# Will this change to a Trainium2 kernel pass its check?

The kernel runs 3 model parts in a row (ast, sdxl, stablelm) on the 8 cores of one Trainium2 chip. It is written with Tile and Bass and kept as a source tree under src/, which a build step joins into one file. The check builds it, runs it in the instruction-level simulator with the race detector on, and compares the outputs with a reference. The source before the change passes.

## The change

~~~diff
--- a/src/ast/layer.py
+++ b/src/ast/layer.py
@@ -16,7 +16,7 @@
         x = p.x_in if i == 0 else p.x
         qkv(k, p, i, x, pieces, warm)
         p.ones = zero_row(k, p.Q)
-        attend(k, p, HEADS, window=(22, 31)[i], filler=constants if i == 1 else None)
+        attend(k, p, HEADS, window=(22, 31)[i], before=constants if i == 1 else None)
         if i == 1:
             sdxl.load_wide(k, ("b_o",))
         pieces = out(k, p, i)
--- a/src/common/attend.py
+++ b/src/common/attend.py
@@ -1,7 +1,7 @@
 from src.common.dims import ACTF, ALU, AXIS, BF16, HEAD, P, SCALE, UNIT
 from src.common.heads import mix_plan
 V_COLS = HEAD + 2
-def attend(k, p, heads, window, filler=None, gelu_next=True):
+def attend(k, p, heads, window, before=None, after=None):
     ex, nc = k.exchange, k.nc
     att = Attention(k, heads, p)
     k.stream.window(window, p.got["v"])
@@ -11,14 +11,16 @@
         ex.send("mix", mix_plan(heads, u, p.mixT, p.mix_in))
     ready_qk = [p.got["k"], p.got["q"], (k.pool, p.ones), (k.act, k.act.at)]
     ex.sent("mix").wait(nc.scalar, ex.sent("mix").at)
-    if filler:
-        filler()
-    k.warm(3 if filler else 10, k.arena.banks[7])
+    if before:
+        before()
+    k.warm(3 if before else 10, k.arena.banks[7])
     att.run(ready_qk, [p.got["v"]], after_unit)
     p.got["mix"] = ex.got("mix", 8 * heads.slots)
-    if gelu_next:
+    if after:
+        after()
+    else:
         nc.scalar.preload_act_table(ACTF.Gelu_apprx_tanh)
-    k.warm(8, k.arena.banks[5])
+        k.warm(8, k.arena.banks[5])
 class Attention:
     def __init__(self, k, heads, p):
         self.k, self.h = k, heads
--- a/src/sdxl/cross_attention.py
+++ b/src/sdxl/cross_attention.py
@@ -10,10 +10,8 @@
     nc, cols = k.nc, p.cols
     sources = [(p.x[:, a:z], tally, mark) for a, z, tally, mark in pieces]
     g, b = (lambda c: cols.get("g_c", c)), (lambda c: cols.get("b_c", c))
-    filler = lambda: memory.keys_values(k, p)
-    ready = layer_norm(k, p.x, sources, EPS, CHUNKS, g, b, k.arena.banks[6:8], on_act=3, filler=filler)
-    memory.send(k, p)
-    for tally, mark in ready:
+    filler = lambda: k.warm(10, k.arena.banks[5])
+    for tally, mark in layer_norm(k, p.x, sources, EPS, CHUNKS, g, b, k.arena.banks[6:8], on_act=3, filler=filler):
         tally.wait(nc.tensor, mark)
     for half, bank in enumerate(k.arena.banks[0:2]):
         w = k.stream.use(f"sdxl_cq{half}")
@@ -109,7 +107,6 @@
     k.pool.wait(nc.tensor, k.pool.at)
     queries(k, p, pieces)
     tally, mark = p.got["memory"]
-    k.stream.window(39, (tally, mark))
     tally.wait(nc.tensor, mark)
     spread = memory.spread_values(k, p)
     k.exchange.sent("mix").wait(nc.vector, k.exchange.sent("mix").at)
--- a/src/sdxl/layer.py
+++ b/src/sdxl/layer.py
@@ -11,7 +11,7 @@
     qkv(k, p, y0, pieces)
     p.ones = zero_row(k, p.Q)
     gather()
-    attend(k, p, HEADS, window=66, gelu_next=False)
+    attend(k, p, HEADS, window=58, before=lambda: memory.keys(k, p), after=lambda: memory.values(k, p))
     p.load_wide(k, ("b_co", "b_down"))
     memory.clear_q2(k, p)
     return out(k, p, y0)
--- a/src/sdxl/memory.py
+++ b/src/sdxl/memory.py
@@ -29,11 +29,8 @@
         k.act.tick(nc.scalar.copy(dst, out.rearrange("p (c m) -> p c m", c=8)))
         bank.give(k.act)
     p.memT_mark = k.act.at
-def keys_values(k, p):
+def keys(k, p):
     turn(k, p)
-    keys(k, p)
-    values(k, p)
-def keys(k, p):
     nc, bank = k.nc, k.arena.banks[4]
     w = k.stream.use("sdxl_ck")
     k.act.wait(nc.tensor, p.memT_mark)
@@ -60,9 +57,7 @@
     k.pe.wait(nc.scalar, m)
     k.act.tick(nc.scalar.copy(p.v_own[:], bank.ap[:, :OWN_KV]))
     bank.give(k.act)
-    p.v_own_mark = k.act.at
-def send(k, p):
-    k.act.wait(k.nc.gpsimd, p.v_own_mark)
+    k.act.wait(nc.gpsimd, k.act.at)
     k.exchange.send("memory", lambda me, to: key_moves(p, me) + value_moves(p, me))
     p.got["memory"] = k.exchange.got("memory", 8)
 def cuts(start, count, *steps):
--- a/src/sdxl/self_attention.py
+++ b/src/sdxl/self_attention.py
@@ -17,7 +17,7 @@
     )
     pieces = pieces + [(0, WIDTH - WRAP, *pieces[-1][2:])]
     share(k, p, norm, y0, pieces, lambda: k.warm(10, k.arena.banks[5]), buffer=p.h_pair, blocks=WRAP // 128)
-    k.stream.window(13, p.got["pair_a"])
+    k.stream.window(23, p.got["pair_a"])
     k.warm(9, k.arena.banks[5])
     for tally, mark in [*p.h_ready, p.got["pair_a"]]:
         tally.wait(k.nc.tensor, mark)
@@ -30,7 +30,7 @@
     k.dve.tick(nc.vector.tensor_tensor(p.xb[:, :WRAP], y0[:, :], bias[:, :WRAP], op=ALU.add))
     m = k.dve.tick(nc.vector.tensor_tensor(p.xb[:, WRAP:], y0[:, : WIDTH - WRAP], bias[:, WRAP:], op=ALU.add))
     tally, mark = p.got["mix"]
-    k.stream.window(26, (tally, mark))
+    k.stream.window(65, (tally, mark), p.got["memory"])
     tally.wait(nc.tensor, mark)
     ex.sent("y0").wait(nc.vector, ex.sent("y0").at)
     return project(k, p, "sdxl_o", p.mix_in, CHUNKS, PIECES, k.arena.banks[0:4], m)
~~~

## Review

The diff moves the memory send and the keys and values from queries in src/sdxl/cross_attention.py into attend. What do the functions turn, keys, values and send in src/sdxl/memory.py read, write, wait for and give back?

~~~text
$ cat -n src/sdxl/memory.py | sed -n '1,80p'
1	from src.common.dims import BF16, HEAD, P
2	from src.sdxl.config import CHUNKS, MEM, MEM_CHUNKS, OWN_KV
3	def constants(k, p):
4	    nc = k.nc
5	    def pool(emit):
6	        k.pool.wait(nc.gpsimd, k.pool.at)
7	        k.pool.tick(emit())
8	    pool(lambda: nc.gpsimd.memset(p.Vc[:, :, HEAD], 1.0))
9	    pool(lambda: nc.gpsimd.memset(p.nmcT[:], 0.0))
10	    pool(lambda: nc.gpsimd.tensor_copy(p.onehot[:], k.ident[:, 0:4].unsqueeze(2).to_broadcast([P, 4, P])))
11	def clear_q2(k, p):
12	    nc = k.nc
13	    k.pe.wait(nc.gpsimd, k.pe.at)
14	    for side, rows in ((0, slice(HEAD, P)), (1, slice(0, HEAD))):
15	        k.pool.wait(nc.gpsimd, k.pool.at)
16	        k.pool.tick(nc.gpsimd.memset(p.q2[rows, :, side, :], 0.0))
17	def turn(k, p):
18	    nc, banks = k.nc, k.arena.banks
19	    k.loaded("mem", nc.tensor)
20	    for h in range(2):
21	        bank = banks[4 + h]
22	        bank.claim(nc.tensor)
23	        out = bank.ap.bitcast(BF16)
24	        for j in range(8):
25	            c = 8 * h + j
26	            ins = nc.tensor.transpose(out[:, j * P : (j + 1) * P], p.mem[:, c * P : (c + 1) * P], k.ident[:])
27	        k.pe.wait(nc.scalar, k.pe.tick(ins))
28	        dst = p.memT[:, 8 * h : 8 * h + 8, :]
29	        k.act.tick(nc.scalar.copy(dst, out.rearrange("p (c m) -> p c m", c=8)))
30	        bank.give(k.act)
31	    p.memT_mark = k.act.at
32	def keys_values(k, p):
33	    turn(k, p)
34	    keys(k, p)
35	    values(k, p)
36	def keys(k, p):
37	    nc, bank = k.nc, k.arena.banks[4]
38	    w = k.stream.use("sdxl_ck")
39	    k.act.wait(nc.tensor, p.memT_mark)
40	    bank.claim(nc.tensor)
41	    for rows, col in ((P, 0), (OWN_KV - P, P)):
42	        for c in range(MEM_CHUNKS):
43	            ins = nc.tensor.matmul(
44	                bank.ap[:rows, col : col + MEM], lhsT=w[:, c, col : col + rows], rhs=p.memT[:, c, :], start=c == 0, stop=c == MEM_CHUNKS - 1
45	            )
46	    m = k.pe.tick(ins)
47	    k.stream.release("sdxl_ck", m)
48	    k.pe.wait(nc.scalar, m)
49	    k.act.tick(nc.scalar.copy(p.k_own[:, 0, :], bank.ap[:, :MEM]))
50	    k.act.tick(nc.scalar.copy(p.k_own[: OWN_KV - P, 1, :], bank.ap[: OWN_KV - P, MEM : 2 * MEM]))
51	    bank.give(k.act)
52	def values(k, p):
53	    nc, bank = k.nc, k.arena.banks[5]
54	    w = k.stream.use("sdxl_cv")
55	    bank.claim(nc.tensor)
56	    for c in range(MEM_CHUNKS):
57	        ins = nc.tensor.matmul(bank.ap[:, :OWN_KV], lhsT=p.memT[:, c, :], rhs=w[:, c, :], start=c == 0, stop=c == MEM_CHUNKS - 1)
58	    m = k.pe.tick(ins)
59	    k.stream.release("sdxl_cv", m)
60	    k.pe.wait(nc.scalar, m)
61	    k.act.tick(nc.scalar.copy(p.v_own[:], bank.ap[:, :OWN_KV]))
62	    bank.give(k.act)
63	    p.v_own_mark = k.act.at
64	def send(k, p):
65	    k.act.wait(k.nc.gpsimd, p.v_own_mark)
66	    k.exchange.send("memory", lambda me, to: key_moves(p, me) + value_moves(p, me))
67	    p.got["memory"] = k.exchange.got("memory", 8)
68	def cuts(start, count, *steps):
69	    edges = {0, count}
70	    for origin, step in steps:
71	        edges |= {e for e in range(1, count) if (start + e - origin) % step == 0}
72	    edges = sorted(edges)
73	    return [(a, b - a) for a, b in zip(edges, edges[1:])]
74	def key_moves(p, me):
75	    out, first = [], OWN_KV * me
76	    for s, n in cuts(first, OWN_KV, (0, P), (first, P)):
77	        g = first + s
78	        out.append((p.k_own[s % P : s % P + n, s // P, :], p.KTc[g % P : g % P + n, g // P, :]))
79	    return out
80	def value_moves(p, me):
~~~

In src/sdxl/memory.py, turn and keys use banks 4 and 5, keys reads sdxl_ck, values reads sdxl_cv with bank 5, and send writes KTc and more on all cores. Which banks does attend (src/common/attend.py) hold around its before and after hooks, and when does it send mix?

~~~text
$ cat -n src/common/attend.py | sed -n '1,80p'
1	from src.common.dims import ACTF, ALU, AXIS, BF16, HEAD, P, SCALE, UNIT
2	from src.common.heads import mix_plan
3	V_COLS = HEAD + 2
4	def attend(k, p, heads, window, filler=None, gelu_next=True):
5	    ex, nc = k.exchange, k.nc
6	    att = Attention(k, heads, p)
7	    k.stream.window(window, p.got["v"])
8	    def after_unit(u):
9	        ex.drain("k", "q", "v")
10	        k.act.wait(nc.gpsimd, k.act.at)
11	        ex.send("mix", mix_plan(heads, u, p.mixT, p.mix_in))
12	    ready_qk = [p.got["k"], p.got["q"], (k.pool, p.ones), (k.act, k.act.at)]
13	    ex.sent("mix").wait(nc.scalar, ex.sent("mix").at)
14	    if filler:
15	        filler()
16	    k.warm(3 if filler else 10, k.arena.banks[7])
17	    att.run(ready_qk, [p.got["v"]], after_unit)
18	    p.got["mix"] = ex.got("mix", 8 * heads.slots)
19	    if gelu_next:
20	        nc.scalar.preload_act_table(ACTF.Gelu_apprx_tanh)
21	    k.warm(8, k.arena.banks[5])
22	class Attention:
23	    def __init__(self, k, heads, p):
24	        self.k, self.h = k, heads
25	        self.Q, self.K, self.V, self.mixT, self.PT, self.mixn = p.Q, p.K, p.V, p.mixT, p.PT, p.mixn
26	        b = k.arena.banks
27	        self.s_banks, self.t_banks, self.a_bank, self.r_bank = b[0:2], [b[2:4], b[4:6]], b[6], b[7]
28	        self.nm2, self.nmb, self.recs = p.maxima
29	        self.row_marks, self.t_marks, self.norm_marks = {}, {}, {}
30	    def run(self, ready_qk, ready_v, after_unit):
31	        nc = self.k.nc
32	        self.ready_v, self.after_unit = ready_v, after_unit
33	        for tally, mark in ready_qk:
34	            tally.wait(nc.tensor, mark)
35	        last = len(self.h.units) - 1
36	        steps = [(u, tb, half) for u in range(last + 1) for tb in range(3) for half in range(2)]
37	        def scores(n, warm=0):
38	            for s in steps[:n]:
39	                self.score(*s)
40	                self.k.warm(warm, self.a_bank, P)
41	            del steps[:n]
42	        scores(6, warm=1)
43	        self.row(0)
44	        scores(2)
45	        lag = None
46	        for u in range(last + 1):
47	            for j in range(3):
48	                self.probs(u, j)
49	                scores(1 if (u, j) > (0, 0) else 2)
50	                if lag is not None:
51	                    self.values(*lag)
52	                lag = (u, j)
53	                if j == 1 and u < last:
54	                    self.row(u + 1)
55	                if j == 2 and u > 0:
56	                    self.turn(u - 1)
57	                scores(1)
58	        self.values(*lag)
59	        self.turn(last)
60	    def score(self, u, tb, half):
61	        k, nc = self.k, self.k.nc
62	        slot, q0, _ = self.h.units[u]
63	        bank = self.s_banks[half]
64	        bank.claim(nc.tensor)
65	        q = self.Q[:, q0 + tb * P : q0 + (tb + 1) * P]
66	        m = k.pe.tick(nc.tensor.matmul(bank.ap[:, :UNIT], lhsT=q, rhs=self.K[:, slot, half * UNIT : (half + 1) * UNIT], start=True, stop=True))
67	        k.pe.wait(nc.vector, m)
68	        k.dve.tick(nc.vector.tensor_reduce(self.nm2[:, u % 2, tb, half : half + 1], bank.ap[:, :UNIT], axis=AXIS.X, op=ALU.max, negate=True))
69	        bank.give(k.dve)
70	        if (tb, half) == (2, 1):
71	            k.dve.wait(nc.vector, k.dve.at)
72	            if u >= 2:
73	                k.pe.wait(nc.vector, self.row_marks[u - 2][0])
74	            nm = self.nm2[:, u % 2]
75	            k.dve.tick(nc.vector.tensor_tensor(self.nmb[:, u % 2, 0:3], nm[:, :, 0], nm[:, :, 1], op=ALU.min))
76	            self.row_marks[u] = [None, k.dve.at]
77	    def row(self, u):
78	        k, nc = self.k, self.k.nc
79	        _, q0, _ = self.h.units[u]
80	        k.dve.wait(nc.tensor, self.row_marks[u][1])
~~~

In src/common/attend.py attention takes banks 0 to 7, the score bank is claimed and given, and after runs once att.run is emitted. Open: memT, mem, k_own, v_own and KTc may now share bytes with attention tiles. Where does src place and use these tiles, and which windows exist in src/sdxl/self_attention.py?

~~~text
$ grep -rnE 'memT|k_own|v_own|KTc|Vc\b|vc_in|nmcT|p\.mem\b|"mem"|"memory"|\.window\(|PT\b|mixn|def stage|h_pair|spread_values' src
src/sdxl/self_attention.py:19:    share(k, p, norm, y0, pieces, lambda: k.warm(10, k.arena.banks[5]), buffer=p.h_pair, blocks=WRAP // 128)
src/sdxl/self_attention.py:20:    k.stream.window(13, p.got["pair_a"])
src/sdxl/self_attention.py:33:    k.stream.window(26, (tally, mark))
src/sdxl/mlp.py:15:        lands_on=("q", "k", "v", "mix", "memory"),
src/sdxl/mlp.py:32:    k.stream.window(17, (k.pe, k.pe.at))
src/sdxl/mlp.py:68:    k.stream.window(9, *got.values())
src/sdxl/plan.py:1:from src.common.arena import KEPT, KEPT_PLAN, SHARED, SHARED_PLAN
src/sdxl/plan.py:32:        self.h_pair, self.h_pair_read = a.shared("sdxl_hT", [P, 2, CHUNKS, OWN], BF16), None
src/sdxl/plan.py:35:        self.Q, self.K, self.V, self.PT, self.mixn, self.mix_in = ast.Q, ast.K, ast.V, ast.PT, ast.mixn, ast.mix_in
src/sdxl/plan.py:38:        self.mem = a.shared("mem", [MEM, MEM_CHUNKS * P], BF16)
src/sdxl/plan.py:39:        self.memT = a.shared("memT", [P, MEM_CHUNKS, MEM], BF16)
src/sdxl/plan.py:40:        self.k_own = a.kept("kvc", [P, 2, MEM], BF16, tag="k_own")
src/sdxl/plan.py:41:        self.v_own = a.put("v_own", [MEM, OWN_KV], BF16, KEPT + KEPT_PLAN["kvc"][0] + 512)
src/sdxl/plan.py:42:        self.KTc = a.shared("KTc", [P, CHUNKS, MEM], BF16)
src/sdxl/plan.py:44:        self.Vc = a.shared("Vc", [MEM, 2 * CHUNKS, HEAD + 2], BF16)
src/sdxl/plan.py:48:        self.nmcT = a.kept("nmcT", [P, 3, 2 * OWN], BF16)
src/sdxl/plan.py:61:        return Columns(k, "sdxl", KEPT + KEPT_PLAN["cols"][0] + 480, parts, SHARED + SHARED_PLAN["scratch"][0] + 256)
src/sdxl/plan.py:64:            Side("mem", lambda: k.side("mem", self.mem[:], k.ins["sdxl_mem"][:, :]), 4096),
src/sdxl/memory.py:8:    pool(lambda: nc.gpsimd.memset(p.Vc[:, :, HEAD], 1.0))
src/sdxl/memory.py:9:    pool(lambda: nc.gpsimd.memset(p.nmcT[:], 0.0))
src/sdxl/memory.py:19:    k.loaded("mem", nc.tensor)
src/sdxl/memory.py:26:            ins = nc.tensor.transpose(out[:, j * P : (j + 1) * P], p.mem[:, c * P : (c + 1) * P], k.ident[:])
src/sdxl/memory.py:28:        dst = p.memT[:, 8 * h : 8 * h + 8, :]
src/sdxl/memory.py:31:    p.memT_mark = k.act.at
src/sdxl/memory.py:39:    k.act.wait(nc.tensor, p.memT_mark)
src/sdxl/memory.py:44:                bank.ap[:rows, col : col + MEM], lhsT=w[:, c, col : col + rows], rhs=p.memT[:, c, :], start=c == 0, stop=c == MEM_CHUNKS - 1
src/sdxl/memory.py:49:    k.act.tick(nc.scalar.copy(p.k_own[:, 0, :], bank.ap[:, :MEM]))
src/sdxl/memory.py:50:    k.act.tick(nc.scalar.copy(p.k_own[: OWN_KV - P, 1, :], bank.ap[: OWN_KV - P, MEM : 2 * MEM]))
src/sdxl/memory.py:57:        ins = nc.tensor.matmul(bank.ap[:, :OWN_KV], lhsT=p.memT[:, c, :], rhs=w[:, c, :], start=c == 0, stop=c == MEM_CHUNKS - 1)
src/sdxl/memory.py:61:    k.act.tick(nc.scalar.copy(p.v_own[:], bank.ap[:, :OWN_KV]))
src/sdxl/memory.py:63:    p.v_own_mark = k.act.at
src/sdxl/memory.py:65:    k.act.wait(k.nc.gpsimd, p.v_own_mark)
src/sdxl/memory.py:66:    k.exchange.send("memory", lambda me, to: key_moves(p, me) + value_moves(p, me))
src/sdxl/memory.py:67:    p.got["memory"] = k.exchange.got("memory", 8)
src/sdxl/memory.py:78:        out.append((p.k_own[s % P : s % P + n, s // P, :], p.KTc[g % P : g % P + n, g // P, :]))
src/sdxl/memory.py:81:    return [(p.v_own[:], p.Vs[:, OWN_KV * me : OWN_KV * (me + 1)])]
src/sdxl/memory.py:82:def spread_values(k, p):
src/sdxl/memory.py:83:    tally, mark = p.got["memory"]
src/sdxl/memory.py:85:    return k.dve.tick(k.nc.vector.tensor_copy(p.Vc[:, :, :HEAD], p.Vs[:].rearrange("m (h e) -> m h e", e=HEAD)))
src/sdxl/cross_attention.py:38:        ins = nc.tensor.matmul(bank.ap[:OWN, j * MEM : (j + 1) * MEM], lhsT=p.q2[:, pair, side, :], rhs=p.KTc[:, pair, :], start=True, stop=True)
(90 lines in all)
~~~

The grep placed mem, memT, k_own, v_own and KTc in src/sdxl/plan.py:38-42 and showed two windows of src/sdxl/self_attention.py at lines 20 and 33; value_moves writes p.Vs. What does plan.py alias, where is Vs, and which loads does it declare?

~~~text
$ cat -n src/sdxl/plan.py | sed -n '1,76p'
1	from src.common.arena import KEPT, KEPT_PLAN, SHARED, SHARED_PLAN
2	from src.common.consts import Columns
3	from src.common.dims import BF16, F32, HEAD, OWN, P, UNIT
4	from src.common.stream import Entry, HalfEntry, Side, rows
5	from src.common.tally import Slot
6	from src.sdxl.config import CHUNKS, HEADS, MEM, MEM_CHUNKS, OWN_BLOCKS, OWN_KV, WIDTH
7	COLUMN_KEYS = ("g_a", "b_a", "g_c", "b_c", "g_m", "b_m", "b_gate", "b_up")
8	WIDE_KEYS = ("b_o", "b_co", "b_down")
9	def halves(k, key):
10	    w = k.ins[f"sdxl_w_{key}"]
11	    return [Entry(f"sdxl_{key}{i}", rows(w, 0, CHUNKS, 640 * i, 640), CHUNKS, 640) for i in range(2)]
12	def memory_weights(k):
13	    return [Entry(f"sdxl_{key}", rows(k.ins[f"sdxl_w_{key}"], 0, MEM_CHUNKS), MEM_CHUNKS, OWN_KV) for key in ("ck", "cv")]
14	def weights(k):
15	    out = [HalfEntry(f"sdxl_{key}", k.ins[f"sdxl_w_{key}"], CHUNKS, HEADS) for key in ("k", "q", "v")]
16	    for key in ("o", "cq", "co"):
17	        out += halves(k, key)
18	    for i in range(2):
19	        for key in ("gate", "up"):
20	            out.append(Entry(f"sdxl_{key}{i}", rows(k.ins[f"sdxl_w_{key}"], 0, CHUNKS, 640 * i, 640), CHUNKS, 640))
21	    out += [Entry(f"sdxl_down{i}", rows(k.ins["sdxl_w_down"], 5 * i, 5), 5, WIDTH) for i in range(2)]
22	    return out
23	class Plan:
24	    def __init__(self, k, ast):
25	        a = k.arena
26	        self.got = ast.got
27	        self.cols = self.columns(k)
28	        self.x = a.kept("x", [OWN, WIDTH], F32, tag="sdxl_x")
29	        self.xb = a.kept("xb", [OWN, WIDTH], F32, tag="sdxl_xb")
30	        self.y1 = a.kept("x", [OWN, WIDTH], BF16, tag="sdxl_y1")
31	        self.wide = a.kept("wide", [OWN, len(WIDE_KEYS), WIDTH], BF16, tag="sdxl_wide")
32	        self.h_pair, self.h_pair_read = a.shared("sdxl_hT", [P, 2, CHUNKS, OWN], BF16), None
33	        self.qT, self.kT = (a.shared(n, [P, CHUNKS // 2, 2 * OWN], BF16, tag=f"sdxl_{n}") for n in ("qT", "kT"))
34	        self.v = a.shared("v", [OWN, 2, WIDTH // 2], BF16, tag="sdxl_v")
35	        self.Q, self.K, self.V, self.PT, self.mixn, self.mix_in = ast.Q, ast.K, ast.V, ast.PT, ast.mixn, ast.mix_in
36	        self.maxima = ast.maxima
37	        self.mixT = a.shared("mixT", [P, 3 * UNIT], BF16, tag="sdxl_mixT")
38	        self.mem = a.shared("mem", [MEM, MEM_CHUNKS * P], BF16)
39	        self.memT = a.shared("memT", [P, MEM_CHUNKS, MEM], BF16)
40	        self.k_own = a.kept("kvc", [P, 2, MEM], BF16, tag="k_own")
41	        self.v_own = a.put("v_own", [MEM, OWN_KV], BF16, KEPT + KEPT_PLAN["kvc"][0] + 512)
42	        self.KTc = a.shared("KTc", [P, CHUNKS, MEM], BF16)
43	        self.Vs = a.shared("Vs", [MEM, WIDTH], BF16)
44	        self.Vc = a.shared("Vc", [MEM, 2 * CHUNKS, HEAD + 2], BF16)
45	        self.onehot = a.kept("onehot", [P, 4, P], BF16)
46	        self.q2 = a.shared("q2", [P, CHUNKS, 2, OWN], BF16)
47	        self.nmc = a.kept("nmc", [OWN, 2 * CHUNKS], BF16)
48	        self.nmcT = a.kept("nmcT", [P, 3, 2 * OWN], BF16)
49	        self.PTc = a.shared("PTc", [P, 2 * CHUNKS, OWN], BF16)
50	        self.mix_tok = a.shared("mix_tok", [OWN, 2 * CHUNKS, HEAD], BF16)
51	        self.rec = a.kept("stats", [OWN, 2 * CHUNKS], F32, tag="sdxl_rec")
52	        self.hT_all = a.shared("hT_all", [P, 4, CHUNKS, OWN], BF16)
53	        self.acts = [Slot(a.shared(f"act{i}", [P, UNIT], BF16)[:]) for i in range(2)]
54	        self.hid = a.shared("hid", [P, OWN_BLOCKS, 4 * OWN], BF16)
55	        self.part = a.shared("sdxl_part", [P, 3, WIDTH], BF16)
56	        self.sums_in = a.shared("sums_in", [OWN, 4, WIDTH], BF16)
57	    def wide_of(self, key):
58	        return self.wide[:, WIDE_KEYS.index(key), :]
59	    def columns(self, k):
60	        parts = [(key, k.ins[f"sdxl_{key}"][:]) for key in COLUMN_KEYS]
61	        return Columns(k, "sdxl", KEPT + KEPT_PLAN["cols"][0] + 480, parts, SHARED + SHARED_PLAN["scratch"][0] + 256)
62	    def memory_items(self, k):
63	        return [
64	            Side("mem", lambda: k.side("mem", self.mem[:], k.ins["sdxl_mem"][:, :]), 4096),
65	            *memory_weights(k),
66	        ]
67	    def load_wide(self, k, keys):
68	        k.dve.wait(k.nc.sync, k.dve.at)
69	        for key in keys:
70	            k.side(f"sdxl_{key}", self.wide_of(key), k.ins[f"sdxl_{key}"][:].partition_broadcast(OWN))
~~~

The tile names of src/sdxl/plan.py:1 come from src/common/arena.py, by the import of KEPT_PLAN and SHARED_PLAN shown by the grep. Which offsets and sizes do mem, memT, KTc, kvc, sdxl_hT and the attention tiles get there, and which of them overlap?

~~~text
$ cat -n src/common/arena.py | sed -n '1,80p'
1	from src.common.dims import BANK, BF16, F32, P
2	from src.common.tally import Slot
3	RING = 91 * 1024
4	KEPT = RING
5	KEPT_PLAN = dict(
6	    ident=(0, 256),
7	    cols=(256, 1024),
8	    wide=(1280, 9216),
9	    x=(10496, 5120),
10	    xb=(15616, 5120),
11	    xn=(20736, 2560),
12	    hT=(23296, 1920),
13	    mix_in=(25216, 1920),
14	    stats=(27136, 192),
15	    small=(27328, 64),
16	    nm2=(27392, 64),
17	    nmb=(27456, 64),
18	    recs=(27520, 64),
19	    onehot=(27584, 1024),
20	    nmc=(28608, 64),
21	    nmcT=(28672, 1152),
22	    kvc=(29824, 832),
23	    lm_tables=(30656, 512),
24	    lm_cos=(31168, 672),
25	    lm_sin=(31840, 672),
26	    lm_masks=(32512, 512),
27	    idle=(33024, 1024),
28	    lm_shift=(34048, 32),
29	    lm_bias=(34080, 32),
30	)
31	KEPT_BYTES = 34112
32	SHARED = KEPT + KEPT_BYTES
33	SHARED_PLAN = dict(
34	    qT=(0, 1920),
35	    kT=(1920, 1920),
36	    v=(3840, 2560),
37	    Q=(6400, 3840),
38	    K=(10240, 4608),
39	    V=(14848, 3840),
40	    PT0=(18688, 4608),
41	    PT1=(23296, 4608),
42	    mixT=(27904, 2304),
43	    mixn0=(30208, 384),
44	    mixn1=(30592, 384),
45	    scratch=(30976, 2304),
46	    KTc=(33280, 2560),
47	    Vs=(18688, 2560),
48	    Vc=(35840, 3840),
49	    sdxl_hT=(57600, 3840),
50	    mem=(62208, 4096),
51	    memT=(49920, 4096),
52	    q2=(21760, 3840),
53	    PTc=(39680, 3840),
54	    mix_tok=(27904, 2560),
55	    hT_all=(49920, 7680),
56	    sdxl_part=(21760, 7680),
57	    ast_hT=(39680, 2304),
58	    ast_hid=(41984, 4608),
59	    ast_part=(46592, 1536),
60	    ast_sums=(48128, 1536),
61	    sums_in=(39680, 10240),
62	    hid=(57600, 7680),
63	    act0=(65280, 768),
64	    act1=(66048, 768),
65	    lm_hT=(0, 7680),
66	    lm_xres=(12288, 1536),
67	    lm_mix_all=(13824, 10240),
68	    lm_q=(24064, 1344),
69	    lm_k=(25408, 1344),
70	    lm_t0=(26752, 1344),
71	    lm_t1=(28096, 1344),
72	    lm_spun0=(29440, 1344),
73	    lm_spun1=(30784, 1344),
74	    lm_Q=(32128, 2688),
75	    lm_K=(34816, 2688),
76	    lm_PT0=(37504, 1920),
77	    lm_PT1=(39424, 1920),
78	    lm_V=(41344, 1600),
79	    lm_mix=(42944, 1536),
80	    lm_mixT=(44480, 1280),
~~~

src/sdxl/plan.py:43 puts Vs in shared memory; arena.py:40 and 47 give Vs bytes 18688 to 21248 and PT0 18688 to 23296, so Vs lies within PT0. mem at 62208, memT at 49920 and KTc at 33280 lie clear of Q to mixn1. Which units of attention read or write PT0, in src/common/attend.py?

~~~text
$ cat -n src/common/attend.py | sed -n '77,150p'
77	    def row(self, u):
78	        k, nc = self.k, self.k.nc
79	        _, q0, _ = self.h.units[u]
80	        k.dve.wait(nc.tensor, self.row_marks[u][1])
81	        self.r_bank.claim(nc.tensor)
82	        out = self.r_bank.ap[HEAD : HEAD + 1]
83	        for tb in range(3):
84	            ins = nc.tensor.matmul(out[:, tb * P : (tb + 1) * P], lhsT=self.nmb[:, u % 2, tb : tb + 1], rhs=k.ident[:], start=True, stop=True)
85	        m = self.row_marks[u][0] = k.pe.tick(ins)
86	        k.pe.wait(nc.scalar, m)
87	        self.row_marks[u][1] = k.act.tick(nc.scalar.copy(self.Q[HEAD : HEAD + 1, q0 : q0 + UNIT], out[:, :UNIT]))
88	        self.r_bank.give(k.act)
89	    def probs(self, u, j):
90	        k, nc = self.k, self.k.nc
91	        slot, q0, _ = self.h.units[u]
92	        if j == 0:
93	            k.act.wait(nc.tensor, self.row_marks[u][1])
94	        pair = self.t_banks[(3 * u + j) % 2]
95	        for i, bank in enumerate(pair):
96	            bank.claim(nc.tensor)
97	            keys = self.K[:, slot, (2 * j + i) * P : (2 * j + i + 1) * P]
98	            ins = nc.tensor.matmul(bank.ap[:, :UNIT], lhsT=keys, rhs=self.Q[:, q0 : q0 + UNIT], start=True, stop=True)
99	        k.pe.wait(nc.scalar, k.pe.tick(ins))
100	        first = 2 + 2 * ((3 * u + j) % 2)
101	        src = k.arena.psum[:, first : first + 2, :UNIT]
102	        pt = self.PT[u % 2]
103	        if j == 0:
104	            pt.claim(nc.scalar)
105	        self.t_marks[u, j] = k.act.tick(nc.scalar.activation(pt.ap[:, 2 * j : 2 * j + 2, :], src, ACTF.Exp, scale=SCALE))
106	        for bank in pair:
107	            bank.give(k.act)
108	    def values(self, u, j):
109	        k, nc = self.k, self.k.nc
110	        slot, _, _ = self.h.units[u]
111	        if (u, j) == (0, 0):
112	            for tally, mark in self.ready_v:
113	                tally.wait(nc.tensor, mark)
114	        if j == 0:
115	            self.a_bank.claim(nc.tensor)
116	        k.act.wait(nc.tensor, self.t_marks[u, j])
117	        pt, n = self.PT[u % 2], HEAD + 1
118	        for c in (2 * j, 2 * j + 1):
119	            v = self.V[:, c, V_COLS * slot : V_COLS * slot + n]
120	            for tb in range(3):
121	                ins = nc.tensor.matmul(
122	                    self.a_bank.ap[:, tb * n : (tb + 1) * n],
123	                    lhsT=pt.ap[:, c, tb * P : (tb + 1) * P],
124	                    rhs=v,
125	                    start=(c, tb) == (0, 0),
126	                    stop=c == 5,
127	                    skip_group_check=True,
128	                )
129	        if j < 2:
130	            return
131	        k.pe.wait(nc.vector, k.pe.tick(ins))
132	        pt.give(k.pe)
133	        sums = self.a_bank.ap[:, : 3 * n].rearrange("t (b n) -> t b n", b=3)
134	        rec = self.recs[:, u % 2, 0:3]
135	        k.dve.wait(nc.vector, k.dve.tick(nc.vector.reciprocal(rec, sums[:, :, HEAD])))
136	        mixn = self.mixn[u % 2]
137	        mixn.claim(nc.vector)
138	        k.dve.tick(nc.vector.tensor_tensor(mixn.ap, sums[:, :, :HEAD], rec.unsqueeze(2).to_broadcast([P, 3, HEAD]), op=ALU.mult))
139	        self.a_bank.give(k.dve)
140	        self.norm_marks[u] = k.dve.at
141	    def turn(self, u):
142	        k, nc = self.k, self.k.nc
143	        slot, q0, _ = self.h.units[u]
144	        rows = self.h.mix_rows(slot)
145	        k.dve.wait(nc.tensor, self.norm_marks[u])
146	        self.r_bank.claim(nc.tensor)
147	        out, mixn = self.r_bank.ap.bitcast(BF16)[rows], self.mixn[u % 2]
148	        for tb in range(3):
149	            ins = nc.tensor.transpose(out[:, tb * P : (tb + 1) * P], mixn.ap[:, tb, :], k.ident[:])
150	        k.pe.wait(nc.scalar, k.pe.tick(ins))
~~~

Vs and PT0 share bytes, so a peer's memory send may reach a core that is still in attention. Where does src define the exchange's send, got, sent and drain?

~~~text
$ grep -rnE 'class Exchange|class Heads|HEADS =|units|def (send|got|sent|drain|ready|open|wait|window|release|use|got|claim|give|warm|mix_plan|gather|prime|feed|add)\b|lands_on|ex\.(ready|open)|exchange\.(ready|open|send)|ex\.send|memory_items' src
src/sdxl/config.py:9:HEADS = Heads(full=2, runs=(((0, 8), (16, 2)), ((8, 8), (18, 2))))
src/sdxl/layer.py:20:def gather(k, p, y1_all):
src/sdxl/layer.py:22:    k.exchange.send("y1", lambda me, to: [(p.y1[:, :], y1_all[me * OWN : (me + 1) * OWN, :])] if to == 0 else [])
src/sdxl/mlp.py:15:        lands_on=("q", "k", "v", "mix", "memory"),
src/sdxl/mlp.py:62:    k.exchange.send("sums", lambda me, to: moves, distances=(slot,), ends=lambda d: f"sums{d}")
src/sdxl/plan.py:62:    def memory_items(self, k):
src/sdxl/memory.py:64:def send(k, p):
src/sdxl/memory.py:66:    k.exchange.send("memory", lambda me, to: key_moves(p, me) + value_moves(p, me))
src/sdxl/cross_attention.py:117:    def warm(n):
src/schedule.py:35:        def warm():
src/schedule.py:67:    return a.items(k) + weights[:at] + s.memory_items(k) + weights[at:] + lm_plan.weights(k)
src/common/core.py:23:    def warm(self, n, bank, cols=512):
src/common/stream.py:29:    def add(self, items):
src/common/stream.py:34:    def use(self, name, eng=None):
src/common/stream.py:42:    def release(self, name, mark=None):
src/common/stream.py:44:    def window(self, kilobytes, *after):
src/common/mlp.py:4:    def __init__(self, chunks, eps, gain, shift, on_act, groups, lands_on=(), **layer_norm):
src/common/mlp.py:6:        self.groups, self.lands_on, self.layer_norm = groups, lands_on, layer_norm
src/common/mlp.py:24:    if c.lands_on:
src/common/mlp.py:25:        ex.drain(*c.lands_on)
src/common/mlp.py:29:    ex.send(c.groups[-1][1], to_slot, distances=list(names), ends=lambda d: names[d])
src/common/tally.py:13:    def wait(self, eng, mark):
src/common/tally.py:21:    def claim(self, eng):
src/common/tally.py:25:    def give(self, tally, mark=None):
src/common/exchange.py:6:class Exchange:
src/common/exchange.py:14:    def sent(self, name):
src/common/exchange.py:18:    def send(self, name, plan, distances=range(CORES), ends=None):
src/common/exchange.py:68:    def got(self, name, senders):
src/common/exchange.py:70:    def drain(self, *names):
src/common/attend.py:11:        ex.send("mix", mix_plan(heads, u, p.mixT, p.mix_in))
src/common/attend.py:35:        last = len(self.h.units) - 1
src/common/attend.py:62:        slot, q0, _ = self.h.units[u]
src/common/attend.py:79:        _, q0, _ = self.h.units[u]
src/common/attend.py:91:        slot, q0, _ = self.h.units[u]
src/common/attend.py:110:        slot, _, _ = self.h.units[u]
src/common/attend.py:143:        slot, q0, _ = self.h.units[u]
src/common/qkv.py:15:        k.exchange.send(name, plan)
src/common/qkv.py:46:    k.exchange.send("v", v_plan(s.heads, p.v, p.V))
src/common/heads.py:2:class Heads:
src/common/heads.py:8:        self.units = [(f, 2 * f * UNIT + h * UNIT, range(4 * h, 4 * h + 4)) for f in range(full) for h in (0, 1)]
(52 lines in all)
~~~

In attend.py:102-132, unit u uses PT[u % 2]: exp on nc.scalar writes it, tensor reads it, and give waits on no peer. The grep found send, sent, got and drain in src/common/exchange.py. Does send (line 18) wait for any sign from the receiving core?

~~~text
$ cat -n src/common/exchange.py | sed -n '1,80p'
1	from concourse import bass
2	from src.common.chip import ARMS, ENGINES, FAR, NEAR, place_of, rank_of
3	from src.common.dims import CORES
4	from src.common.tally import Tally
5	PORTS = 32
6	class Exchange:
7	    def __init__(self, k):
8	        self.k, self.nc = k, k.nc
9	        self.arrivals, self.departures = {}, {}
10	    def arrived(self, name):
11	        if name not in self.arrivals:
12	            self.arrivals[name] = Tally(self.k.tc, f"arrived_{name}")
13	        return self.arrivals[name]
14	    def sent(self, name):
15	        if name not in self.departures:
16	            self.departures[name] = Tally(self.k.tc, f"sent_{name}")
17	        return self.departures[name]
18	    def send(self, name, plan, distances=range(CORES), ends=None):
19	        ends = ends or (lambda d: name)
20	        for d in distances:
21	            self.arrived(ends(d))
22	        counts, idle = set(), []
23	        for arm in self.nc.gpsimd.switch_core_id(n=ARMS):
24	            me = rank_of(arm)
25	            transfers = []
26	            for mask, group in ((NEAR, range(0, 4)), (FAR, range(4, 8))):
27	                pieces = []
28	                for d in distances:
29	                    if d not in group:
30	                        continue
31	                    moves = plan(me, me ^ d)
32	                    end = dict(write_sem=self.arrived(ends(d)).sem, **place_of(arm, me ^ d))
33	                    moves = [m for src, dst in moves for m in cut(src, dst)]
34	                    if mask == FAR:
35	                        moves = moves[len(moves) // 2 :] + moves[: len(moves) // 2]
36	                    pieces += [([src], [bass.Dst(dst, **end)]) for src, dst in moves]
37	                if pieces:
38	                    transfers.append(bass.RemoteDMATransfer(dma_engine_mask=mask, pieces=pieces))
39	            if transfers:
40	                self.nc.gpsimd.remote_dma_fused(transfers, local_sem=self.sent(name).sem)
41	                counts.add(ENGINES * len(transfers))
42	            else:
43	                idle.append(rank_of(arm))
44	        assert len(counts) == 1, (name, counts)
45	        if idle:
46	            for arm in self.nc.gpsimd.switch_core_id(n=ARMS):
47	                if rank_of(arm) in idle:
48	                    self.nc.gpsimd.sem_inc(self.sent(name).sem, max(counts))
49	        self.sent(name).expect(counts.pop())
50	    def spread(self, name, src, slot):
51	        self.send(name, lambda me, to: [(src, slot(me))], distances=(2, 4, 6, 1), ends=lambda d: f"{name}{d}")
52	        for arm in self.nc.vector.switch_core_id(n=ARMS):
53	            self.nc.vector.tensor_copy(slot(rank_of(arm)), src).then_inc(self.k.dve.sem, 1)
54	        self.k.dve.expect(1)
55	        marks = [(self.k.dve, self.k.dve.at), self.got(f"{name}1", 1)]
56	        for d in (2, 4, 6):
57	            tally, mark = self.got(f"{name}{d}", 1)
58	            marks.append((tally, mark))
59	            tally.wait(self.nc.gpsimd, mark)
60	            self.send(f"{name}_on", lambda me, to, d=d: [(slot(me ^ d), slot(me ^ d))], distances=(1,))
61	        return marks + [self.got(f"{name}_on", 3)]
62	    def reached(self, eng, marks, halfway):
63	        tally, mark = marks[2]
64	        tally.wait(eng, mark)
65	        halfway()
66	        for tally, mark in marks:
67	            tally.wait(eng, mark)
68	    def got(self, name, senders):
69	        return self.arrived(name), self.arrived(name).expect(ENGINES * senders)
70	    def drain(self, *names):
71	        for name, tally in self.departures.items():
72	            if not names or name in names:
73	                tally.wait(self.nc.gpsimd, tally.at)
74	def cut(src, dst):
75	    side = dst if "SB" in str(dst.space) else src
76	    first, n = side.start_partition(), side.shape[0]
77	    edges = [0] + [e for e in range(1, n) if (first + e) % PORTS == 0] + [n]
78	    return [(src[a:z], dst[a:z]) for a, z in zip(edges, edges[1:])]
~~~

Exchange.send in src/common/exchange.py:18-49 waits for no peer, so only the sender's earlier waits can order memory. Hazards: Vs over PT0 on a peer; ck and cv used before the o weights; window sizes; mem load timing. How does src/common/stream.py order use, release, window and side loads?

~~~text
$ cat -n src/common/stream.py | sed -n '1,80p'
1	from src.common.arena import RING
2	from src.common.chip import ARMS, rank_of
3	from src.common.dims import HEAD, P
4	from src.common.tally import Tally
5	STEP = 3200
6	AHEAD = 4
7	class Entry:
8	    def __init__(self, name, src, chunks, cols):
9	        self.name, self.src, self.chunks, self.cols = name, src, chunks, cols
10	        self.bytes = 2 * chunks * cols
11	        self.offset = self.ap = None
12	        self.marks = []
13	        self.freed = None
14	class HalfEntry(Entry):
15	    def __init__(self, name, w, chunks, heads):
16	        self.w, self.widths = w, [n * HEAD for _, n in heads.runs[0]]
17	        self.firsts = [[first * HEAD for first, _ in half] for half in heads.runs]
18	        super().__init__(name, None, chunks, sum(self.widths))
19	class Side:
20	    def __init__(self, name, emit, size):
21	        self.name, self.emit, self.bytes = name, emit, size
22	class Stream:
23	    def __init__(self, k):
24	        self.k, self.nc, self.eng = k, k.nc, k.nc.sync
25	        self.sems = [Tally(k.tc, f"load{i}") for i in range(2 * AHEAD)]
26	        self.queue, self.resident, self.by_name, self.late = [], [], {}, []
27	        self.head = 0
28	        self.steps = []
29	    def add(self, items):
30	        self.queue += items
31	        for e in items:
32	            assert e.name not in self.by_name, e.name
33	            self.by_name[e.name] = e
34	    def use(self, name, eng=None):
35	        e = self.by_name[name]
36	        while e.ap is None:
37	            self.late.append(self.queue[0].name)
38	            assert self._next(), f"{name}: the ring is too small for this order"
39	        for tally, mark in e.marks:
40	            tally.wait(eng or self.nc.tensor, mark)
41	        return e.ap
42	    def release(self, name, mark=None):
43	        self.by_name[name].freed = self.k.pe.at if mark is None else mark
44	    def window(self, kilobytes, *after):
45	        left = 1024 * kilobytes
46	        while self.queue and self.queue[0].bytes <= left:
47	            size = self.queue[0].bytes
48	            for tally, mark in after:
49	                tally.wait(self.eng, mark)
50	            if not self._next():
51	                return
52	            left -= size
53	    def _next(self):
54	        e = self.queue[0]
55	        if isinstance(e, Side):
56	            self.queue.pop(0)
57	            e.emit()
58	            return True
59	        at = self.head if self.head + e.bytes <= RING else 0
60	        over = [r for r in self.resident if r.offset < at + e.bytes and r.offset + r.bytes > at]
61	        if any(r.freed is None for r in over):
62	            return False
63	        self.queue.pop(0)
64	        for r in over:
65	            self.k.pe.wait(self.eng, r.freed)
66	        self.resident = [r for r in self.resident if r not in over] + [e]
67	        e.offset = at
68	        flat = self.k.arena.ring[:, at // 2 : at // 2 + e.bytes // 2]
69	        e.ap = flat.rearrange("p (c m) -> p c m", c=e.chunks)
70	        step = max(1, STEP // (2 * e.cols))
71	        for c in range(0, e.chunks, step):
72	            part = slice(c, min(c + step, e.chunks))
73	            if isinstance(e, HalfEntry):
74	                self._step(lambda rank: self._half(e, part, rank % 2), by_rank=True, loads=2)
75	            else:
76	                self._step(lambda rank: [(e.ap[:, part], e.src[:, part])])
77	        e.marks = self.steps[-AHEAD:]
78	        self.head = at + e.bytes
79	        return True
80	    def _half(self, e, part, half):
~~~

The earlier grep found memory_items inserted at src/schedule.py:67 with weights[:at], while the diff now uses sdxl_ck and sdxl_cv within attend, ahead of the o weights. What is at in src/schedule.py?

~~~text
$ cat -n src/schedule.py | sed -n '10,70p'
10	from src.sdxl import layer as sdxl
11	from src.sdxl import memory
12	from src.sdxl import plan as sdxl_plan
13	from src.stablelm import layer as lm
14	from src.stablelm import plan as lm_plan
15	from src.stablelm.config import BLOCKS
16	def run(tc, ins, outs):
17	    nc = tc.nc
18	    k = Core(tc, ins, outs)
19	    k.norm = NormBuffers(k)
20	    y0_all = nc.dram_tensor("y0_all", [TOKENS, 768], BF16)
21	    y1_all = nc.dram_tensor("y1_all", [TOKENS, 1280], BF16)
22	    a = ast_plan.Plan(k)
23	    s = sdxl_plan.Plan(k, a)
24	    q = lm_plan.Plan(k, s)
25	    with section(k, "ast"):
26	        k.stream.add(stream_order(k, a, s, q))
27	        k.stream.window(2)
28	        a.cols.load(nc.sync)
29	        k.stream.window(10)
30	        q.load_table(k)
31	        k.start_warm()
32	        identity(k)
33	        k.norm.start(k)
34	        memory.constants(k, s)
35	        def warm():
36	            k.warm(10, k.arena.banks[5])
37	        def constants():
38	            s.cols.turn(k.arena.banks[5])
39	            lm_plan.constants(k, q, *k.arena.banks[4:6])
40	        def more_loads(h_arrived):
41	            k.stream.window(8, h_arrived)
42	            s.cols.load(nc.sync)
43	            q.cols.load(nc.sync)
44	            q.load_angles(k)
45	        a.more_loads = more_loads
46	        pieces = ast.run(k, a, warm, constants, s)
47	    with section(k, "sdxl_attention", apart=(y0_all,), late=lambda: hand_over(k, y0_all, "y0", ranks=(0,))):
48	        pieces = sdxl.attention(k, s, a.y0, pieces, a.x_mark, lambda: ast.gather(k, a, y0_all))
49	    store(tc, outs[0], y0_all)
50	    with section(k, "sdxl"):
51	        pieces = sdxl.rest(k, s, pieces, lambda: lm.clear(k, q))
52	    with section(k, "lm_norm", apart=(y1_all,), late=lambda: hand_over(k, y1_all, "y1", ranks=(0,), eng=nc.sync)):
53	        lm.norm(k, q, pieces)
54	        sdxl.gather(k, s, y1_all)
55	    store(tc, outs[1], y1_all)
56	    with section(k, "lm", apart=q.rows):
57	        lm.rest(k, q)
58	        for t in range(3):
59	            hand_over(k, q.rows[t], f"lm_y{t}", ranks=(0,))
60	        k.exchange.drain()
61	    for (first, n), rows in zip(BLOCKS, q.rows):
62	        store(tc, outs[2][first : first + n, :], rows)
63	    print("loads outside the windows:", k.stream.late)
64	def stream_order(k, a, s, q):
65	    weights = sdxl_plan.weights(k)
66	    at = [e.name for e in weights].index("sdxl_o0")
67	    return a.items(k) + weights[:at] + s.memory_items(k) + weights[at:] + lm_plan.weights(k)
68	def store(tc, out, src):
69	    for arm in tc.SwitchCoreId([mybir.EngineType.SP]):
70	        if rank_of(arm) == 0:
~~~

The grep showed src/sdxl/config.py:9 with full=2 and src/common/heads.py:8 building units per full head for two halves. How many units does an SDXL core run, and is the last of them on PT[0]?

~~~text
$ cat -n src/common/heads.py | sed -n '1,60p'
1	from src.common.dims import CORES, HALF, HEAD, OWN, P, TOKENS, UNIT
2	class Heads:
3	    def __init__(self, full, runs):
4	        self.full, self.slots, self.runs = full, full + 1, runs
5	        self.halves = [[h for first, n in half for h in range(first, first + n)] for half in runs]
6	        for rank in range(CORES):
7	            assert {self.half(self.head(rank, s)) for s in range(self.slots)} == {0, 1}
8	        self.units = [(f, 2 * f * UNIT + h * UNIT, range(4 * h, 4 * h + 4)) for f in range(full) for h in (0, 1)]
9	        self.units.append((full, 2 * full * UNIT, range(CORES)))
10	    def head(self, rank, slot):
11	        return CORES * slot + rank if slot < self.full else CORES * slot + rank // 2
12	    def half(self, head):
13	        return 0 if head in self.halves[0] else 1
14	    def made_by(self, me, to):
15	        mine = self.halves[me % 2]
16	        return [(s, mine.index(self.head(to, s))) for s in range(self.slots) if self.head(to, s) in mine]
17	    def queries(self, rank, slot):
18	        return (0, OWN) if slot < self.full else (rank % 2 * HALF, HALF)
19	    def mix_col(self, slot):
20	        return TOKENS if slot == 2 else 0
21	    def mix_rows(self, slot):
22	        return slice(HEAD, P) if slot == 1 else slice(0, HEAD)
23	def rows_of(head):
24	    return slice(head % 2 * HEAD, head % 2 * HEAD + HEAD)
25	def token_runs(rank, first=0, count=OWN, at=None):
26	    start = OWN * rank + first if at is None else at
27	    out, done = [], 0
28	    while done < count:
29	        chunk, p = divmod(start + done, P)
30	        n = min(count - done, P - p)
31	        out.append((first + done, n, chunk, p))
32	        done += n
33	    return out
34	def k_plan(h, kT, K):
35	    def plan(me, to):
36	        out = []
37	        for s, i in h.made_by(me, to):
38	            for group, rank in enumerate((me, me ^ 1)):
39	                src = kT[rows_of(i), i // 2, group * OWN : (group + 1) * OWN]
40	                out.append((src, K[0:HEAD, s, OWN * rank : OWN * (rank + 1)]))
41	        return out
42	    return plan
43	def q_plan(h, qT, Q):
44	    def plan(me, to):
45	        out = []
46	        for s, i in h.made_by(me, to):
47	            first, n = h.queries(to, s)
48	            for group, rank in enumerate((me, me ^ 1)):
49	                at, col = group * OWN + first, 2 * s * UNIT + n * rank
50	                out.append((qT[rows_of(i), i // 2, at : at + n], Q[0:HEAD, col : col + n]))
51	        return out
52	    return plan
53	def v_plan(h, v, V):
54	    def plan(me, to):
55	        out = []
56	        for s, i in h.made_by(me, to):
57	            col = (HEAD + 2) * s
58	            for group, rank in enumerate((me, me ^ 1)):
59	                for row, n, chunk, p in token_runs(rank):
60	                    out.append((v[row : row + n, group, i * HEAD : (i + 1) * HEAD], V[p : p + n, chunk, col : col + HEAD]))
~~~

heads.py:8-9 gives five units at full=2, so the last unit, 4, takes PT[0]; stream.py and schedule.py:66-67 already put mem, ck and cv ahead of sdxl_o0. src/sdxl/plan.py:35 takes PT from the AST plan. Is PT[0] placed at PT0, and what else in src names those bytes or waits on the memory or mix arrival?

~~~text
$ grep -rnE '\bPT\b|PT0|PT1|PT\{|"PT|got\["(mix|memory)"\]|Vs\b' src
src/sdxl/self_attention.py:32:    tally, mark = p.got["mix"]
src/sdxl/plan.py:35:        self.Q, self.K, self.V, self.PT, self.mixn, self.mix_in = ast.Q, ast.K, ast.V, ast.PT, ast.mixn, ast.mix_in
src/sdxl/plan.py:43:        self.Vs = a.shared("Vs", [MEM, WIDTH], BF16)
src/sdxl/plan.py:49:        self.PTc = a.shared("PTc", [P, 2 * CHUNKS, OWN], BF16)
src/sdxl/memory.py:67:    p.got["memory"] = k.exchange.got("memory", 8)
src/sdxl/memory.py:81:    return [(p.v_own[:], p.Vs[:, OWN_KV * me : OWN_KV * (me + 1)])]
src/sdxl/memory.py:83:    tally, mark = p.got["memory"]
src/sdxl/memory.py:85:    return k.dve.tick(k.nc.vector.tensor_copy(p.Vc[:, :, :HEAD], p.Vs[:].rearrange("m (h e) -> m h e", e=HEAD)))
src/sdxl/cross_attention.py:111:    tally, mark = p.got["memory"]
src/common/arena.py:40:    PT0=(18688, 4608),
src/common/arena.py:41:    PT1=(23296, 4608),
src/common/arena.py:47:    Vs=(18688, 2560),
src/common/arena.py:76:    lm_PT0=(37504, 1920),
src/common/arena.py:77:    lm_PT1=(39424, 1920),
src/common/attend.py:18:    p.got["mix"] = ex.got("mix", 8 * heads.slots)
src/common/attend.py:25:        self.Q, self.K, self.V, self.mixT, self.PT, self.mixn = p.Q, p.K, p.V, p.mixT, p.PT, p.mixn
src/common/attend.py:102:        pt = self.PT[u % 2]
src/common/attend.py:117:        pt, n = self.PT[u % 2], HEAD + 1
src/ast/plan.py:31:        self.x_in = a.put("x_in", [OWN, WIDTH], BF16, SHARED + SHARED_PLAN["PT1"][0])
src/ast/plan.py:44:        self.PT = [Slot(a.shared(f"PT{i}", [P, 6, UNIT], BF16)[:]) for i in range(2)]
src/ast/attention.py:33:    tally, mark = p.got["mix"]
src/stablelm/plan.py:41:        self.PT = [Slot(a.shared(f"lm_PT{i}", [P, 3, POSITIONS], BF16)[:]) for i in range(2)]
src/stablelm/attention.py:30:    pt = p.PT[h % 2]
src/stablelm/attention.py:46:    bank, pt = k.arena.banks[5 + h % 2], p.PT[h % 2]
~~~

Yes: src/ast/plan.py:44 places PT[0] at PT0, and arena.py:40 and 47 start PT0 and Vs at 18688 bytes. The lines read show no wait by a memory sender for a peer's last exp or values; the mix wait comes later. Does the run report this unordered write to Vs?

## Verdict

1. The change sends memory at the end of attend, through after, instead of in queries, after out.
2. Vs over PT0, likely fires: arena.py:40 and 47 give PT0 bytes 18688 to 23296 (18688 + 4608) and Vs 18688 to 21248 (18688 + 2560). ast/plan.py:44 makes PT[0] of PT0; sdxl/plan.py:35 reuses it. heads.py:8-9 gives units 0 to 4, so the last one uses PT[0]: nc.scalar writes it (attend.py:105), nc.tensor reads it (120-127).
3. Before: self_attention.py:32-34 made nc.tensor wait for mix from all cores, the last part of each core's mix being sent after its last unit, ahead of keys_values and send. That ordered a peer's PT0 reads before the Vs write.
4. Now: memory.values waits on local pe and act marks; exchange.py:18-49 waits for no receiver. A fast core writes Vs (memory.py:81) while a slower peer may write or read PT0. The got memory waits guard readers of Vs, not PT0.
5. Loads, closed for order: schedule.py:66-67 puts mem, ck and cv before sdxl_o0, and stream.py:34-38 loads ck and cv late if needed. Ring refusal is likely absent; not every size was traced.
6. Other tiles: KTc (33280), memT (49920) and mem (62208) lie beyond mixn1's end, 30592 + 384. Banks 4 and 5 are claimed and given. A later reuse of mem bytes stays open but is likely safe.
7. The unordered Vs write weighs most: data race.

Forecast: data race.

## The check

~~~text
tile_stack_ast_sdxl_stablelm.py: 38 modules, 2179 lines
E   concourse.bass_interp.WorkerRaceCondition: Worker process crashed during simulation: 1 (exit code 1), 3 (exit code 1), 4 (exit code 1), 5 (exit code 1), 8 (exit code 1)
E   Worker 1 raised bass_rust.RaceCondition: Multi-core race on timed_kernel/Vs_143: prior op issued by core 0, current op issued by core 3 (detected on core 0)
E   WRITE(timed_kernel/Vs_143) without proper synchronization with prior op READ(timed_kernel/PT0_119) which is core 0 PE instruction #1124, but this WRITE is only synchronized with core 0 PE instructions through #909.
E   Prior Instruction I-22058 :  PE Matmult out=[dt.float32@psum_set+3072:[[4096, 128], [1, 65]]] in=[dt.bfloat16@timed_kernel/V_111_set+330:[[1188, 128], [1, 65]], dt.bfloat16@timed_kernel/PT0_119_set+384:[[2304, 128], [1, 128]]] start_tensor_calc=False stop_tensor_calc=False tile_size=(128, 128) tile_position=(0, 0)  layer=timed_kernel
E   Current Instruction I-22650 :  PL RemoteDMAHostgenTriggerAnt out=[dt.bfloat16@timed_kernel/KTc_142_set+123264:[[1280, 32], [1, 128]], dt.bfloat16@timed_kernel/KTc_142_set+512:[[1280, 32], [1, 128]], dt.bfloat16@timed_kernel/KTc_142_set+41472:[[1280, 32], [1, 128]], dt.bfloat16@timed_kernel/KTc_142_set+82432:[[1280, 32], [1, 128]], dt.bfloat16@timed_kernel/KTc_142_set+123392:[[1280, 32], [1, 128]], dt.bfloat16@timed_kernel/Vs_143_set+480:[[1280, 32], [1, 160]], dt.bfloat16@timed_kernel/Vs_143_set+41440:[[1280, 32], [1, 160]], dt.bfloat16@timed_kernel/Vs_143_set+82400:[[1280, 32], [1, 160]], dt.bfloat16@timed_kernel/Vs_143_set+123360:[[1280, 32], [1, 160]], dt.bfloat16@timed_kernel/KTc_142_set+123264:[[1280, 32], [1, 128]], dt.bfloat16@timed_kernel/KTc_142_set+512:[[1280, 32], [1, 128]], dt.bfloat16@timed_kernel/KTc_142_set+41472:[[1280, 32], [1, 128]], dt.bfloat16@timed_kernel/KTc_142_set+82432:[[1280, 32], [1, 128]], dt.bfloat16@timed_kernel/KTc_142_set+123392:[[1280, 32], [1, 128]], dt.bfloat16@timed_kernel/Vs_143_set+480:[[1280, 32], [1, 160]], dt.bfloat16@timed_kernel/Vs_143_s
E   Prior READ AP: PhysicalAccessPattern(ap=[[2304, 128], [1, 128]], offset=384, dtype=dt.bfloat16, dynamic_ap_info=None, memref='timed_kernel/PT0_119', memsetref='timed_kernel/PT0_119_set', shape_register=None, bass_ap=None)
E   Current WRITE AP: PhysicalAccessPattern(ap=[[1280, 32], [1, 160]], offset=123360, dtype=dt.bfloat16, dynamic_ap_info=None, memref='timed_kernel/Vs_143', memsetref='timed_kernel/Vs_143_set', shape_register=None, bass_ap=None)
E   Shadow view of prior READ:454
E   Shadow view of current WRITE:1602
E   Prior Instruction Traceback:
E     File "test_sim_stack_ast_sdxl_stablelm.py", line 1161, in test_tile_stack_ast_sdxl_stablelm
E       _rtest()
E     File "test_sim_stack_ast_sdxl_stablelm.py", line 867, in test_tile_stack_ast_sdxl_stablelm
E       _ret = tile_stack_ast_sdxl_stablelm_kernel(tc, ins, outs)
E     File "src/main.py:26, in tile_stack_ast_sdxl_stablelm_kernel
E       schedule__run(tc, ins, outs)
E     File "src/schedule.py:48, in schedule__run
E       pieces = sdxl_layer__attention(k, s, a.y0, pieces, a.x_mark, lambda: ast_layer__gather(k, a, y0_all))
E     File "src/sdxl/layer.py:14, in sdxl_layer__attention
E       common_attend__attend(k, p, sdxl_config__HEADS, window=58, before=lambda: sdxl_memory__keys(k, p), after=lambda: sdxl_memory__values(k, p))
E     File "src/common/attend.py:17, in common_attend__attend
E       att.run(ready_qk, [p.got["v"]], after_unit)
E     File "src/common/attend.py:53, in run
E       self.values(*lag)
E     File "src/common/attend.py:123, in values
E       ins = nc.tensor.matmul(
E   Current Instruction Traceback:
E     File "test_sim_stack_ast_sdxl_stablelm.py", line 1161, in test_tile_stack_ast_sdxl_stablelm
E       _rtest()
E     File "test_sim_stack_ast_sdxl_stablelm.py", line 867, in test_tile_stack_ast_sdxl_stablelm
E       _ret = tile_stack_ast_sdxl_stablelm_kernel(tc, ins, outs)
E     File "src/main.py:26, in tile_stack_ast_sdxl_stablelm_kernel
E       schedule__run(tc, ins, outs
E   (The other workers' errors are in this exception's `raised`, and on stderr.)
1 failed
~~~

## Finding the cause

The run shows core 3's write to Vs racing with core 0's matmul read of PT0 at attend.py:123, as the layout at arena.py:40 and 47 implied. Which tiles stand past line 80 of src/common/arena.py, and which 2560 bytes could Vs take instead?

~~~text
$ cat -n src/common/arena.py | sed -n '78,135p'
78	    lm_V=(41344, 1600),
79	    lm_mix=(42944, 1536),
80	    lm_mixT=(44480, 1280),
81	    lm_vT=(45760, 1344),
82	    lm_x_odd=(47104, 2560),
83	    lm_y=(49664, 1536),
84	)
85	SHARED_BYTES = 66816
86	TOTAL = SHARED + SHARED_BYTES
87	class Arena:
88	    def __init__(self, nc):
89	        self.nc = nc
90	        base = nc.alloc_sbuf_tensor("arena", [P, TOTAL // 4], F32)
91	        self.start = nc.sbuf_base - TOTAL if nc.sbuf_base >= TOTAL else 0
92	        self.base = base
93	        self.placed = []
94	        self.ring = self.put("ring", [P, RING // 2], BF16, 0)
95	        self.psum = nc.alloc_psum_tensor("psum", [P, 8, BANK], F32)
96	        self.banks = [Slot(self.psum[:, i, :]) for i in range(8)]
97	    def put(self, name, shape, dtype, offset):
98	        t = self.nc.alloc_sbuf_tensor_at(name, list(shape), dtype, offset=self.start + offset)
99	        self.placed.append(t)
100	        return t
101	    def kept(self, name, shape, dtype, tag=None):
102	        off, size = KEPT_PLAN[name]
103	        return self._fit(tag or name, shape, dtype, KEPT + off, size)
104	    def shared(self, name, shape, dtype, tag=None):
105	        off, size = SHARED_PLAN[name]
106	        return self._fit(tag or name, shape, dtype, SHARED + off, size)
107	    def _fit(self, name, shape, dtype, offset, size):
108	        need = (2 if dtype == BF16 else 4)
109	        for n in shape[1:]:
110	            need *= n
111	        assert need <= size, (name, shape, need, size)
112	        return self.put(name, shape, dtype, offset)
~~~

sums_in (39680 to 49920) holds PTc and several AST tiles, and hT_all starts at 49920. To judge sums_in as a place for Vs: in src/sdxl/mlp.py, which peers write it, and after which waits?

~~~text
$ cat -n src/sdxl/mlp.py | sed -n '1,80p'
1	from src.common.dims import ALU, OWN, P
2	from src.common.heads import token_runs
3	from src.common.mlp import Mlp, Norm, biased, hidden, share
4	from src.sdxl.config import CHUNKS, EPS, OWN_BLOCKS, PIECES
5	ORDER = (2, 1, 0)
6	def mlp(k, p, pieces, after_share):
7	    cols = p.cols
8	    norm = Norm(
9	        CHUNKS,
10	        EPS,
11	        lambda c: cols.get("g_m", c),
12	        lambda c: cols.get("b_m", c),
13	        on_act=3,
14	        groups=(((0, 1), "pair"), ((2, 3), "die")),
15	        lands_on=("q", "k", "v", "mix", "memory"),
16	    )
17	    c = Mlp(
18	        "sdxl",
19	        CHUNKS,
20	        OWN_BLOCKS,
21	        gated=True,
22	        bias=lambda name, m: cols.get(f"b_{name}", m),
23	        wide=("sdxl_b_down", p.wide_of("b_down")),
24	        norm=norm,
25	        entry=lambda name, m: (f"sdxl_{name}{m // 5}", m % 5, m % 5 == 4),
26	        windows=dict(pair=13, die=60),
27	    )
28	    share(k, p, norm, p.x, pieces, lambda: k.warm(10, k.arena.banks[5]))
29	    after_share()
30	    xb_mark = biased(k, p, c)
31	    hidden(k, p, c)
32	    k.stream.window(17, (k.pe, k.pe.at))
33	    partial(k, p)
34	    return collect(k, p, xb_mark)
35	def partial(k, p):
36	    nc, banks = k.nc, k.arena.banks
37	    n = 0
38	    for tb in ORDER:
39	        for _, _, at, cols in PIECES:
40	            bank = banks[n % 6]
41	            bank.claim(nc.tensor)
42	            for m in range(OWN_BLOCKS):
43	                w = k.stream.use(f"sdxl_down{m // 5}")
44	                lhsT = p.hid[:, m, tb * P : (tb + 1) * P]
45	                ins = nc.tensor.matmul(bank.ap[:, :cols], lhsT=lhsT, rhs=w[:, m % 5, at : at + cols], start=m == 0, stop=m == OWN_BLOCKS - 1)
46	            eng, tally = ((nc.vector, k.dve), (nc.scalar, k.act))[n % 2]
47	            k.pe.wait(eng, k.pe.tick(ins))
48	            dst, src = p.part[:, tb, at : at + cols], bank.ap[:, :cols]
49	            tally.tick(nc.vector.tensor_copy(dst, src) if tally is k.dve else nc.scalar.copy(dst, src))
50	            bank.give(tally)
51	            n += 1
52	        for slot in (3, 2, 1):
53	            if OWN * slot // P == tb:
54	                for tally in (k.dve, k.act):
55	                    tally.wait(nc.gpsimd, tally.at)
56	                send_slot(k, p, slot)
57	    for i in range(2):
58	        k.stream.release(f"sdxl_down{i}")
59	def send_slot(k, p, slot):
60	    runs = token_runs(0, at=OWN * slot)
61	    moves = [(p.part[q : q + n, chunk, :], p.sums_in[row : row + n, slot, :]) for row, n, chunk, q in runs]
62	    k.exchange.send("sums", lambda me, to: moves, distances=(slot,), ends=lambda d: f"sums{d}")
63	def collect(k, p, xb_mark):
64	    nc, ex, out = k.nc, k.exchange, []
65	    got = {slot: ex.got(f"sums{slot}", 1) for slot in (3, 2, 1)}
66	    for tally in (k.dve, k.act):
67	        tally.wait(nc.tensor, tally.at)
68	    k.stream.window(9, *got.values())
69	    banks = k.arena.banks[0:4]
70	    for slot in (0, 3, 2, 1):
71	        if slot:
72	            tally, mark = got[slot]
73	            tally.wait(nc.tensor, mark)
74	        for (_, _, at, cols), bank in zip(PIECES, banks):
75	            part = slice(at, at + cols)
76	            if slot == 0:
77	                bank.claim(nc.tensor)
78	            rhs = p.sums_in[:, slot, part] if slot else p.part[:OWN, 0, part]
79	            ins = nc.tensor.matmul(bank.ap[:OWN, :cols], lhsT=k.ident[:OWN, :OWN], rhs=rhs, start=slot == 0, stop=slot == 1)
80	            if slot == 1:
~~~

The MLP of SDXL goes through src/common/mlp.py, where line 29 sends to slots and line 25 drains lands_on. After which local waits does a core send its normalised rows and later its sums to the others?

~~~text
$ cat -n src/common/mlp.py | sed -n '1,60p'
1	from src.common.dims import ACTF, ALU, OWN, P
2	from src.common.norm import layer_norm
3	class Norm:
4	    def __init__(self, chunks, eps, gain, shift, on_act, groups, lands_on=(), **layer_norm):
5	        self.chunks, self.eps, self.gain, self.shift, self.on_act = chunks, eps, gain, shift, on_act
6	        self.groups, self.lands_on, self.layer_norm = groups, lands_on, layer_norm
7	class Mlp:
8	    def __init__(self, layer, chunks, blocks, gated, bias, wide, norm, entry, windows):
9	        self.layer, self.chunks, self.blocks, self.gated = layer, chunks, blocks, gated
10	        self.bias, self.wide, self.groups, self.norm, self.entry, self.windows = bias, wide, norm.groups, norm, entry, windows
11	        self.width = chunks * P
12	def share(k, p, c, x, pieces, filler=None, buffer=None, blocks=None):
13	    nc, ex = k.nc, k.exchange
14	    sources = [(x[:, a:z], tally, mark) for a, z, tally, mark in pieces]
15	    buffer = p.hT_all if buffer is None else buffer
16	    out, sent = buffer[:, 0], ex.sent(c.groups[-1][1])
17	    for eng in (nc.vector, nc.scalar):
18	        sent.wait(eng, sent.at)
19	        if p.h_pair_read:
20	            p.h_pair_read[0].wait(eng, p.h_pair_read[1])
21	    p.h_ready = layer_norm(k, x, sources, c.eps, blocks or c.chunks, c.gain, c.shift, k.arena.banks[6:8], c.on_act, out=out, filler=filler, **c.layer_norm)
22	    for tally, mark in p.h_ready:
23	        tally.wait(nc.gpsimd, mark)
24	    if c.lands_on:
25	        ex.drain(*c.lands_on)
26	    src = out.rearrange("p c n -> p (c n)")
27	    names = {s: name for slots, name in c.groups for s in slots if s}
28	    to_slot = lambda me, to: [(src, buffer[:, me ^ to].rearrange("p c n -> p (c n)"))]
29	    ex.send(c.groups[-1][1], to_slot, distances=list(names), ends=lambda d: names[d])
30	    for slots, name in c.groups:
31	        p.got[name] = ex.got(name, sum(1 for s in slots if s))
32	def biased(k, p, c):
33	    k.loaded(c.wide[0], k.nc.vector)
34	    return k.dve.tick(k.nc.vector.tensor_tensor(p.xb[:, : c.width], p.x[:, : c.width], c.wide[1], op=ALU.add))
35	def hidden(k, p, c):
36	    nc, banks = k.nc, k.arena.banks
37	    unit = 0
38	    k.warm(8, banks[5])
39	    names = ("gate", "up") if c.gated else ("up",)
40	    for tally, mark in p.h_ready:
41	        tally.wait(nc.tensor, mark)
42	    for slots, got in c.groups:
43	        tally, mark = p.got[got]
44	        tally.wait(nc.tensor, mark)
45	        if c.windows.get(got):
46	            k.stream.window(c.windows[got], (tally, mark))
47	        n = len(slots)
48	        cols = slice(slots[0] * OWN, (slots[-1] + 1) * OWN)
49	        for m in range(c.blocks):
50	            out = p.hid[:, m, cols]
51	            for i, name in enumerate(names):
52	                bank = banks[(len(names) * unit + i) % 6]
53	                entry, block, last = c.entry(name, m)
54	                w = k.stream.use(entry)
55	                bank.claim(nc.tensor)
56	                for j in range(c.chunks):
57	                    ins = nc.tensor.matmul(
58	                        bank.ap[:, : n * OWN].rearrange("p (r n) -> p r n", r=n),
59	                        lhsT=w[:, j, block * P : (block + 1) * P],
60	                        rhs=p.hT_all[:, slots[0] : slots[-1] + 1, j, :],
~~~

Vs needs bytes that earlier AST tiles and later lm tiles leave alone while it lives. Which lines of src use ast_hid, ast_part, PTc and sums_in?

~~~text
$ grep -rnE 'ast_h|ast_part|ast_sums|\.hid\b|\.part\b|\.sums_in\b|PTc\b|hT_all\b|def clear|clear\(|lm_mix|"lm_|memset' src
src/sdxl/mlp.py:44:                lhsT = p.hid[:, m, tb * P : (tb + 1) * P]
src/sdxl/mlp.py:48:            dst, src = p.part[:, tb, at : at + cols], bank.ap[:, :cols]
src/sdxl/mlp.py:61:    moves = [(p.part[q : q + n, chunk, :], p.sums_in[row : row + n, slot, :]) for row, n, chunk, q in runs]
src/sdxl/mlp.py:78:            rhs = p.sums_in[:, slot, part] if slot else p.part[:OWN, 0, part]
src/sdxl/plan.py:49:        self.PTc = a.shared("PTc", [P, 2 * CHUNKS, OWN], BF16)
src/sdxl/plan.py:52:        self.hT_all = a.shared("hT_all", [P, 4, CHUNKS, OWN], BF16)
src/sdxl/plan.py:54:        self.hid = a.shared("hid", [P, OWN_BLOCKS, 4 * OWN], BF16)
src/sdxl/plan.py:55:        self.part = a.shared("sdxl_part", [P, 3, WIDTH], BF16)
src/sdxl/plan.py:56:        self.sums_in = a.shared("sums_in", [OWN, 4, WIDTH], BF16)
src/sdxl/memory.py:8:    pool(lambda: nc.gpsimd.memset(p.Vc[:, :, HEAD], 1.0))
src/sdxl/memory.py:9:    pool(lambda: nc.gpsimd.memset(p.nmcT[:], 0.0))
src/sdxl/memory.py:11:def clear_q2(k, p):
src/sdxl/memory.py:16:        k.pool.tick(nc.gpsimd.memset(p.q2[rows, :, side, :], 0.0))
src/sdxl/cross_attention.py:69:        dst = p.PTc[:, 2 * first + 4 * half : 2 * first + 4 * half + 4, :].rearrange("p h n -> p (h n)")
src/sdxl/cross_attention.py:83:            ins = nc.tensor.matmul(bank.ap[:OWN, j * V_COLS : (j + 1) * V_COLS], lhsT=p.PTc[:, h, :], rhs=p.Vc[:, h, :V_COLS], start=True, stop=True)
src/schedule.py:51:        pieces = sdxl.rest(k, s, pieces, lambda: lm.clear(k, q))
src/schedule.py:52:    with section(k, "lm_norm", apart=(y1_all,), late=lambda: hand_over(k, y1_all, "y1", ranks=(0,), eng=nc.sync)):
src/schedule.py:59:            hand_over(k, q.rows[t], f"lm_y{t}", ranks=(0,))
src/common/norm.py:12:        k.pool.tick(k.nc.gpsimd.memset(self.small[:, 7:8], -0.5))
src/common/arena.py:53:    PTc=(39680, 3840),
src/common/arena.py:55:    hT_all=(49920, 7680),
src/common/arena.py:57:    ast_hT=(39680, 2304),
src/common/arena.py:58:    ast_hid=(41984, 4608),
src/common/arena.py:59:    ast_part=(46592, 1536),
src/common/arena.py:60:    ast_sums=(48128, 1536),
src/common/arena.py:67:    lm_mix_all=(13824, 10240),
src/common/arena.py:79:    lm_mix=(42944, 1536),
src/common/arena.py:80:    lm_mixT=(44480, 1280),
src/common/core.py:21:        self.dve.tick(self.nc.vector.memset(self.idle[:], 0.0))
src/common/mlp.py:15:    buffer = p.hT_all if buffer is None else buffer
src/common/mlp.py:50:            out = p.hid[:, m, cols]
src/common/mlp.py:60:                        rhs=p.hT_all[:, slots[0] : slots[-1] + 1, j, :],
src/common/consts.py:4:    m = k.pool.tick(nc.gpsimd.memset(ident[:], 1.0))
src/common/consts.py:51:def clear_qk(k, Q, K, V):
src/common/consts.py:53:    k.dve.tick(nc.vector.memset(Q[64:P], 0.0))
src/common/consts.py:54:    k.dve.tick(nc.vector.memset(K[64:P], 0.0))
src/common/consts.py:55:    k.dve.tick(nc.vector.memset(V[:, :, 64::66], 1.0))
src/common/consts.py:62:    return k.pool.tick(nc.gpsimd.memset(Q[64:65], 0.0))
src/ast/mlp.py:26:        lhsT = p.hid[:, m, group * OWN : (group + 1) * OWN]
src/ast/mlp.py:35:        k.dve.tick(nc.vector.tensor_copy(p.part[:, at : at + cols], bank.ap[:OWN, :cols]))
(99 lines in all)
~~~

Offset 43520 would put Vs at 43520 to 46080: after PTc's end, 39680 + 3840, and inside ast_hid and sums_in. SDXL sums to a peer follow hT from that peer (common/mlp.py:42-44). Does src/common/qkv.py make each core wait for q, k, v of all cores, sent after their AST work?

~~~text
$ cat -n src/common/qkv.py | sed -n '1,60p'
1	from src.common.dims import ALU, OWN, P
2	from src.common.heads import k_plan, q_plan, v_plan
3	PAIR = 2 * OWN
4	class Split:
5	    def __init__(self, layer, heads, chunks, blocks, pieces, bias=None, v_bias=None):
6	        self.layer, self.heads, self.chunks, self.blocks, self.pieces = layer, heads, chunks, blocks, pieces
7	        self.bias, self.v_bias = bias, v_bias
8	def kqv(k, p, s):
9	    nc, banks = k.nc, k.arena.banks
10	    at = 0
11	    for name, out in (("k", p.kT), ("q", p.qT)):
12	        channel_blocks(k, p, s, name, out, [banks[(at + n) % 6] for n in range(len(s.blocks))])
13	        at += len(s.blocks)
14	        plan = k_plan(s.heads, p.kT, p.K) if name == "k" else q_plan(s.heads, p.qT, p.Q)
15	        k.exchange.send(name, plan)
16	        p.got[name] = k.exchange.got(name, 8)
17	    w = k.stream.use(f"{s.layer}_v")
18	    n = 0
19	    for group in range(2):
20	        for first, cols in s.pieces:
21	            bank = banks[(6 + n) % 8]
22	            bank.claim(nc.tensor)
23	            for c in range(s.chunks):
24	                ins = nc.tensor.matmul(
25	                    bank.ap[:OWN, :cols], lhsT=p.h_pair[:, group, c, :], rhs=w[:, c, first : first + cols], start=c == 0, stop=c == s.chunks - 1
26	                )
27	            m = k.pe.tick(ins)
28	            act = s.v_bias is None and n % 2 == 1
29	            eng, tally = (nc.scalar, k.act) if act else (nc.vector, k.dve)
30	            k.pe.wait(eng, m)
31	            if n < 2:
32	                k.exchange.sent("v").wait(eng, k.exchange.sent("v").at)
33	            dst, src = p.v[:, group, first : first + cols], bank.ap[:OWN, :cols]
34	            if act:
35	                k.act.tick(nc.scalar.copy(dst, src))
36	            elif s.v_bias is None:
37	                k.dve.tick(nc.vector.tensor_copy(dst, src))
38	            else:
39	                k.dve.tick(nc.vector.tensor_tensor(dst, src, s.v_bias(first, cols), op=ALU.add))
40	            bank.give(tally)
41	            n += 1
42	    k.stream.release(f"{s.layer}_v")
43	    p.h_pair_read = (k.pe, k.pe.at)
44	    k.dve.wait(nc.gpsimd, k.dve.at)
45	    k.act.wait(nc.gpsimd, k.act.at)
46	    k.exchange.send("v", v_plan(s.heads, p.v, p.V))
47	    p.got["v"] = k.exchange.got("v", 8)
48	def channel_blocks(k, p, s, name, out, banks):
49	    nc, first = k.nc, 0
50	    w = k.stream.use(f"{s.layer}_{name}")
51	    for n, bank in zip(s.blocks, banks):
52	        bank.claim(nc.tensor)
53	        for j in range(n):
54	            col = (first + j) * P
55	            dst = bank.ap[:, j * PAIR : (j + 1) * PAIR].rearrange("p (g n) -> p g n", g=2)
56	            for c in range(s.chunks):
57	                ins = nc.tensor.matmul(dst, lhsT=w[:, c, col : col + P], rhs=p.h_pair[:, :, c, :], start=c == 0, stop=c == s.chunks - 1)
58	        m = k.pe.tick(ins)
59	        act = s.bias is None and name == "q"
60	        eng, tally = (nc.scalar, k.act) if act else (nc.vector, k.dve)
~~~

The grep showed src/ast/mlp.py:26 reading ast_hid as lhsT and line 35 writing the partial sums. Do these reads of ast_hid stand on nc.tensor ahead of what a core later sends as q, k and v?

~~~text
$ cat -n src/ast/mlp.py | sed -n '1,70p'
1	from src.ast.config import CHUNKS, EPS, OWN_BLOCKS, PIECES
2	from src.common.dims import ALU, OWN
3	from src.common.mlp import Mlp, Norm, biased, hidden, share
4	def mlp(k, p, i, pieces, last, filler):
5	    cols = p.cols
6	    norm = Norm(CHUNKS, EPS, lambda c: cols.get(("g_m", i), c), lambda c: cols.get(("b_m", i), c), on_act=2, groups=(((0, 1), "pair"),))
7	    c = Mlp(
8	        f"ast{i}",
9	        CHUNKS,
10	        OWN_BLOCKS,
11	        gated=False,
12	        bias=lambda name, m: cols.get(("b_up", i), m),
13	        wide=(f"b_down{i}", p.wide_of("b_down", i)),
14	        norm=norm,
15	        entry=lambda name, m: (f"ast{i}_up{m // CHUNKS}", m % CHUNKS, m % CHUNKS == CHUNKS - 1),
16	        windows=dict(pair=35),
17	    )
18	    share(k, p, norm, p.x, pieces, filler)
19	    xb_mark = biased(k, p, c)
20	    hidden(k, p, c)
21	    sibling(k, p, i)
22	    return own(k, p, i, xb_mark, p.y0 if last else p.x)
23	def product(k, p, i, group, bank, at, cols, stop):
24	    for m in range(OWN_BLOCKS):
25	        w = k.stream.use(f"ast{i}_down{m // CHUNKS}")
26	        lhsT = p.hid[:, m, group * OWN : (group + 1) * OWN]
27	        ins = k.nc.tensor.matmul(bank.ap[:OWN, :cols], lhsT=lhsT, rhs=w[:, m % CHUNKS, at : at + cols], start=m == 0, stop=stop and m == OWN_BLOCKS - 1)
28	    return ins
29	def sibling(k, p, i):
30	    nc, ex = k.nc, k.exchange
31	    ex.sent("sum").wait(nc.vector, ex.sent("sum").at)
32	    for (_, _, at, cols), bank in zip(PIECES, k.arena.banks[0:2]):
33	        bank.claim(nc.tensor)
34	        k.pe.wait(nc.vector, k.pe.tick(product(k, p, i, 1, bank, at, cols, True)))
35	        k.dve.tick(nc.vector.tensor_copy(p.part[:, at : at + cols], bank.ap[:OWN, :cols]))
36	        bank.give(k.dve)
37	    k.dve.wait(nc.gpsimd, k.dve.at)
38	    ex.send("sum", lambda me, to: [(p.part[:], p.sums_in[:])], distances=(1,))
39	    p.got["sum"] = ex.got("sum", 1)
40	def own(k, p, i, xb_mark, x):
41	    nc, out = k.nc, []
42	    banks = k.arena.banks[2:4]
43	    for (_, _, at, cols), bank in zip(PIECES, banks):
44	        bank.claim(nc.tensor)
45	        ins = product(k, p, i, 0, bank, at, cols, False)
46	    m = k.pe.tick(ins)
47	    for j in range(2):
48	        k.stream.release(f"ast{i}_down{j}", m)
49	    tally, mark = p.got["sum"]
50	    tally.wait(nc.tensor, mark)
51	    for (_, _, at, cols), bank in zip(PIECES, banks):
52	        part = slice(at, at + cols)
53	        ins = nc.tensor.matmul(bank.ap[:OWN, :cols], lhsT=k.ident[:OWN, :OWN], rhs=p.sums_in[:, part], start=False, stop=True)
54	        k.pe.wait(nc.vector, k.pe.tick(ins))
55	        k.dve.wait(nc.vector, xb_mark)
56	        m = k.dve.tick(nc.vector.tensor_tensor(x[:, part], bank.ap[:OWN, :cols], p.xb[:, part], op=ALU.add))
57	        bank.give(k.dve)
58	        out.append((at, at + cols, k.dve, m))
59	    p.x_mark = k.dve.at
60	    return out
~~~

Spread_values in src/sdxl/memory.py:82-85 reads Vs on the vector engine, and PTc is written in src/sdxl/cross_attention.py:69. Does the code there finish with Vs before the outputs that the SDXL MLP shares, so that sums_in may cover Vs later?

~~~text
$ cat -n src/sdxl/cross_attention.py | sed -n '60,135p'
60	    for half in range(count // 2):
61	        bank = k.arena.banks[2 + half]
62	        bank.claim(nc.tensor)
63	        for j in range(2):
64	            pair = first + 2 * half + j
65	            out = bank.ap[:, j * 2 * OWN : (j + 1) * 2 * OWN]
66	            nc.tensor.matmul(out, lhsT=p.KTc[:, pair, :], rhs=p.q2[:, pair].rearrange("p s n -> p (s n)"), start=True, stop=False)
67	            ins = nc.tensor.matmul(out, lhsT=p.onehot[:, pair - first, :], rhs=p.nmcT[:, g, :], start=False, stop=True)
68	        k.pe.wait(nc.scalar, k.pe.tick(ins))
69	        dst = p.PTc[:, 2 * first + 4 * half : 2 * first + 4 * half + 4, :].rearrange("p h n -> p (h n)")
70	        marks.append(k.act.tick(nc.scalar.activation(dst, bank.ap[:, : 4 * OWN], ACTF.Exp, scale=SCALE)))
71	        bank.give(k.act)
72	    return marks
73	def values(k, p, g, marks):
74	    nc = k.nc
75	    first, count = GROUPS[g]
76	    for half in range(count // 2):
77	        bank = k.arena.banks[4 + half]
78	        k.act.wait(nc.tensor, marks[half])
79	        bank.claim(nc.tensor)
80	        heads = slice(2 * first + 4 * half, 2 * first + 4 * half + 4)
81	        for j in range(4):
82	            h = heads.start + j
83	            ins = nc.tensor.matmul(bank.ap[:OWN, j * V_COLS : (j + 1) * V_COLS], lhsT=p.PTc[:, h, :], rhs=p.Vc[:, h, :V_COLS], start=True, stop=True)
84	        k.pe.wait(nc.vector, k.pe.tick(ins))
85	        src = bank.ap[:OWN, : 4 * V_COLS].rearrange("t (j e) -> t j e", j=4)
86	        rec = p.rec[:, heads]
87	        k.dve.wait(nc.vector, k.dve.tick(nc.vector.reciprocal(rec, src[:, :, HEAD])))
88	        wide = rec.unsqueeze(2).to_broadcast([OWN, 4, HEAD])
89	        k.dve.tick(nc.vector.tensor_tensor(p.mix_tok[:, heads, :], src[:, :, :HEAD], wide, op=ALU.mult))
90	        bank.give(k.dve)
91	    return k.dve.at
92	def turn(k, p, g, mark):
93	    nc, bank = k.nc, k.arena.banks[6]
94	    first, count = GROUPS[g]
95	    k.dve.wait(nc.tensor, mark)
96	    bank.claim(nc.tensor)
97	    out = bank.ap.bitcast(BF16)
98	    for j in range(count):
99	        src = p.mix_tok[:, 2 * (first + j) : 2 * (first + j) + 2, :].rearrange("t h e -> t (h e)")
100	        ins = nc.tensor.transpose(out[:, j * OWN : (j + 1) * OWN], src, k.ident[:OWN, :OWN])
101	    k.pe.wait(nc.scalar, k.pe.tick(ins))
102	    src = out[:, : count * OWN].rearrange("e (j t) -> e j t", j=count)
103	    k.act.tick(nc.scalar.copy(p.mix_in[:, first : first + count, :], src))
104	    bank.give(k.act)
105	def cross(k, p, pieces):
106	    nc = k.nc
107	    k.pool.wait(nc.tensor, k.pool.at)
108	    queries(k, p, pieces)
109	    tally, mark = p.got["memory"]
110	    tally.wait(nc.tensor, mark)
111	    spread = memory.spread_values(k, p)
112	    k.exchange.sent("mix").wait(nc.vector, k.exchange.sent("mix").at)
113	    k.pe.wait(nc.scalar, k.pe.at)
114	    def warm(n):
115	        k.warm(n, k.arena.banks[5])
116	    marks = [scores(k, p, 0), scores(k, p, 1)]
117	    warm(3)
118	    marks += [scores(k, p, 2), scores(k, p, 3)]
119	    rows = [maxima(k, p, 0, marks[1])]
120	    marks.append(scores(k, p, 4))
121	    warm(2)
122	    done = [probs(k, p, 0, rows[0])]
123	    rows.append(maxima(k, p, 1, marks[3]))
124	    rows.append(maxima(k, p, 2, marks[4]))
125	    warm(2)
126	    done.append(probs(k, p, 1, rows[1]))
127	    k.dve.wait(nc.tensor, spread)
128	    m = values(k, p, 0, done[0])
129	    done.append(probs(k, p, 2, rows[2]))
130	    nc.scalar.preload_act_table(ACTF.Gelu_apprx_tanh)
131	    warm(2)
132	    turn(k, p, 0, m)
133	    m = values(k, p, 1, done[1])
134	    turn(k, p, 1, m)
135	    warm(2)
~~~

Yes: qkv.py:16 and 47 expect eight senders each, and attend.py:33-34 and 111-113 wait for them, ast/mlp.py:26 reads ast_hid before those sends, and cross_attention.py:127 waits for spread before PE uses Vc. Does moving Vs to 43520, clear of PT0 and PTc, end the race between core 3's write and core 0's read?

The message names core 3's memory write to Vs against core 0's matmul read of PT0, attend.py:123. Arena.py:40 and 47 put both at 18688. The diff's after=memory.values in sdxl/layer.py:14 sends the sender's columns of Vs once its own attention ends. Exchange.send waits for no receiver, and the mix wait of self_attention.py:34 now follows, so a slower peer may still be in attention. Offset 43520 starts at PTc's end, 39680 + 3840; Vs ends at 46080, inside ast_hid (41984 to 46592) and sums_in (39680 to 49920). A peer reads ast_hid before sending q, k and v, which the memory sender has awaited; a peer spreads Vs before it shares hT, which precedes SDXL sums sent to it.

~~~diff
--- a/src/common/arena.py
+++ b/src/common/arena.py
@@ -44,7 +44,7 @@
     mixn1=(30592, 384),
     scratch=(30976, 2304),
     KTc=(33280, 2560),
-    Vs=(18688, 2560),
+    Vs=(43520, 2560),
     Vc=(35840, 3840),
     sdxl_hT=(57600, 3840),
     mem=(62208, 4096),
~~~

The kernel likely passes: early memory rows land in bytes 43520 to 46080, which attention does not use, and the AST reads and SDXL sums there are ordered by the q, k, v and hT arrivals. The remaining risk is a later lm tile or a ring window.

~~~text
tile_stack_ast_sdxl_stablelm.py: 38 modules, 2179 lines
Relative error of output 0 in the simulator: 3.789e-03
Relative error of output 1 in the simulator: 4.636e-03
Relative error of output 2 in the simulator: 4.814e-03
1 passed
~~~

## Why

In src/common/arena.py, lines 40 and 47 started PT0 and Vs at the same shared offset, 18688. The change sent memory from the after hook of attend, once the sender's own attention was done, ahead of the wait for mix in src/sdxl/self_attention.py:34. Exchange.send holds no wait for a receiver, so a peer's last unit, which uses PT[0], could still be reading PT0. The run reported RaceCondition: core 3's write to Vs against core 0's matmul read of PT0 at src/common/attend.py:123. Moving Vs alone to 43520 made the kernel pass with the early send kept.

Here, Vs over PT0 held while the memory send followed the wait for every core's mix, failed when the send came ahead of that wait, and the early send held once Vs lay apart from PT0.

Read before the verdict: src/sdxl/memory.py:1-80, src/common/attend.py:1-80, src/sdxl/plan.py:1-76, src/common/arena.py:1-80, src/common/attend.py:77-150, src/common/exchange.py:1-80, src/common/stream.py:1-80, src/schedule.py:10-70, src/common/heads.py:1-60.
